# Will this change to a Trainium2 kernel pass its check?

The kernel runs 3 model parts in a row (switch, bloom560, glmedge) on the 8 cores of one Trainium2 chip. It is written with Tile and Bass and kept as a source tree under src/, which a build step joins into one file. The check builds it, runs it in the instruction-level simulator with the race detector on, and compares the outputs with a reference. The source before the change passes.

## The change

~~~diff
--- a/src/bloom560/sections.py
+++ b/src/bloom560/sections.py
@@ -32,11 +32,11 @@
         biases = prepare.biases(k)
         warm(k, 3, 9)
         after(k, k.nc.sync, "zall2_1")
-        load.load_up(k, (6,))
+        load.load_up(k, (3, 4, 5, 6))
         k.dve.wait(k.nc.sync, biases)
         load.load_up(k, (2, 7))
         load.load_row_biases(k)
-        load.load_down(k, range(4))
+        load.load_down(k, range(3))
         attention.attention(k, biases)
 def feed(k):
     nc = k.nc
@@ -52,7 +52,7 @@
         warm(k, 2, 7)
         arrived, *ticks = outproj.project(k)
         k.pe.wait(nc.sync, arrived)
-        late = load.load_down(k, range(4, 8))
+        late = load.load_down(k, range(3, 8))
         k.pe.wait(nc.sync, ticks[1])
         loaded = glm_load.load_gate_up(k) | {"g": gain}
         ready = outproj.norm(k, ticks)
--- a/src/switch/attention.py
+++ b/src/switch/attention.py
@@ -4,29 +4,28 @@
 class Attention(Units):
     units = [(0, i, 1024) for i in range(8)] + [(1, i, 1024) for i in range(4)]
     on_dve = (1, 3, 5, 7, 9)
-    def __init__(self, k, tokens, keys, queries, first_v, ones):
+    def __init__(self, k, tokens, keys, queries, ones):
         super().__init__(k)
         a = k.a
         self.key, self.v = a.k1, a.v1
         self.s, self.p, self.pt, self.nat, self.negm, self.rec, self.back = a.s1, a.p1, a.pt1, a.nat1, a.negm1, a.rec1, a.flip
         self.tokens, self.ones, self.ready = tokens, ones, {0: [*keys, queries]}
-        self.v0 = qkv.values(k, 0, first_v, ones)
-    def second_q(self):
-        self.q1 = qkv.project(self.k, qkv.Q, 1, self.tokens)
+    def first_v(self):
+        self.v0 = qkv.values(self.k, 0, qkv.project_v(self.k, 0, self.tokens, range(3, 4)), self.ones)
+    def second(self):
+        k = self.k
+        k.act.wait(k.nc.tensor, self.v0)
+        self.q1 = qkv.project(k, qkv.Q, 1, self.tokens)
+        self.ready[4] = [qkv.queries(k, 1, self.q1, on_act=True)]
     def second_v(self):
-        self.ready[4] = [qkv.queries(self.k, 1, self.q1, on_act=True)]
-        self.pv1 = qkv.project_v(self.k, 1, self.tokens, range(4))
-    def take_v(self):
         k = self.k
-        self.v1 = qkv.values(k, 1, self.pv1, self.ones)
+        self.v1 = qkv.values(k, 1, qkv.project_v(k, 1, self.tokens, range(4)), self.ones)
         k.act.wait(k.nc.vector, self.ready[4][0][1])
         self.qb = qkv.query_b(k, self.q1)
         self.ready[8] = [(k.dve, self.qb)]
     def score(self, u):
         for counter, tick in self.ready.get(u, ()):
             counter.wait(self.k.nc.tensor, tick)
-        if u == 0:
-            self.k.act.wait(self.k.nc.tensor, self.v0)
         super().score(u)
     def turn(self, u):
         if u == 1:
@@ -49,5 +48,5 @@
         out = mix[0:64, :, 64 * g : 64 * g + 64] if g < 2 else mix[64:128, :, bass.ds(self.k.half * 64, 64)]
         return out.rearrange("p s (b j) -> p b s j", b=2), turned.rearrange("p (b s j) -> p b s j", b=2, s=8)
     def run(self):
-        super().run({0: self.second_q, 1: self.second_v, 2: self.take_v})
+        super().run({0: self.first_v, 1: self.second, 2: self.second_v})
 
--- a/src/switch/outproj.py
+++ b/src/switch/outproj.py
@@ -13,8 +13,7 @@
     for lo, hi in WIDE:
         for r in range(8):
             last = nc.tensor.matmul(a.ps[:, lo:hi], a.got1[:, r, :], a.wo1[:, r, lo:hi], start=False, stop=r == 7)
-            if r == 7 or not ticks:
-                ticks.append(k.pe(last))
+        ticks.append(k.pe(last))
     return ticks
 def select(k, ticks):
     nc, a, pe, act, dve = k.nc, k.a, k.pe, k.act, k.dve
--- a/src/switch/qkv.py
+++ b/src/switch/qkv.py
@@ -32,19 +32,20 @@
     a, v = k.a, k.nc.vector
     k.pe.wait(v, projected)
     return k.dve(v.tensor_scalar_mul(tiles(a.qb1[:], back=True), natural(a.ps[:, bass.ds(k.half * 512 + 3072, 512)]), a.sides[:, 1:2]))
+VALUES = (7, 5)
 def project_v(k, n, tokens, parts):
     nc, a = k.nc, k.a
     for i in parts:
         at = 512 * n + 128 * i
         for t in range(KT):
             tokens.wait(nc.tensor, "out", n, t)
-            last = nc.tensor.matmul(a.bank(1 + 4 * n)[:, 128 * i : 128 * i + 128], a.h1t[:, t, at : at + 128], heads(k, V, t), start=t == 0, stop=t == KT - 1)
+            last = nc.tensor.matmul(a.bank(VALUES[n])[:, 128 * i : 128 * i + 128], a.h1t[:, t, at : at + 128], heads(k, V, t), start=t == 0, stop=t == KT - 1)
     return k.pe(last)
 def values(k, n, projected, ones):
     a, s = k.a, k.nc.scalar
     k.pe.wait(s, projected)
     k.pool.wait(s, ones)
-    v = a.bank(1 + 4 * n).rearrange("p (i c) -> p i c", i=4)
+    v = a.bank(VALUES[n]).rearrange("p (i c) -> p i c", i=4)
     for head, at in ((0, k.half_s * 64), (1, 64 - k.half_s * 64)):
         last = s.copy(a.v1[:, 4 * n : 4 * n + 4, head, 0:64], v[:, :, bass.ds(at, 64)])
     return k.act(last)
--- a/src/switch/sections.py
+++ b/src/switch/sections.py
@@ -22,9 +22,9 @@
         left_out = prepare.zero(k)
         got_x = front.load_x(k, 0)
         got_c = columns.direct(k, a.ga1, "switch_g_a", 6)
-        got_w = qkv.load_w(k, (qkv.K, qkv.Q))
+        got_w = qkv.load_w(k, (qkv.K,))
         got_x |= front.load_x(k, 1)
-        got_w |= qkv.load_w(k, (qkv.V,))
+        got_w |= qkv.load_w(k, (qkv.Q, qkv.V))
         k.find_index()
         got_b = load.load_bias(k)
         load.load_out_projection(k)
@@ -51,16 +51,20 @@
             x.scale(i)
             if i % 2:
                 x.turn(i // 2)
+        x.square(4)
         k.dve.wait(nc.vector, gain)
-        for b in range(3):
-            x.out(0, b)
-        landed(nc.tensor, *got_w.values())
+        x.out(0, 1)
+        x.square(5)
+        x.rstd(2)
+        x.out(0, 0)
+        x.out(0, 2)
+        landed(nc.tensor, got_w[qkv.K])
         first_k = qkv.project(k, qkv.K, 0, x)
+        landed(nc.tensor, got_w[qkv.Q])
         first_q = qkv.project(k, qkv.Q, 0, x)
-        for i in range(4, 8):
-            x.square(i)
-            if i % 2:
-                x.rstd(i // 2)
+        x.square(6)
+        x.square(7)
+        x.rstd(3)
         for i in range(4, 8):
             x.scale(i)
             if i % 2:
@@ -68,9 +72,10 @@
         keys = [qkv.keys(k, 0, first_k, on_act=True)]
         for b in range(3):
             x.out(1, b)
-        first_v = qkv.project_v(k, 0, x, range(1))
+        landed(nc.tensor, got_w[qkv.V])
+        qkv.project_v(k, 0, x, range(2))
         second_k = qkv.project(k, qkv.K, 1, x)
-        first_v = qkv.project_v(k, 0, x, range(1, 4))
+        qkv.project_v(k, 0, x, range(2, 3))
         k.dve.wait(nc.scalar, sides)
         queries = qkv.queries(k, 0, first_q, on_act=True)
         keys.append(qkv.keys(k, 1, second_k, on_act=False))
@@ -78,7 +83,7 @@
             nc.vector.wait_ge(*ticket)
         k.pool.wait(nc.vector, zeros)
         k.pool.wait(nc.tensor, late)
-        attention.Attention(k, x, keys, queries, first_v, ones).run()
+        attention.Attention(k, x, keys, queries, ones).run()
         warm(k, 0, 4)
 def dispatch(k):
     a = k.a
@@ -95,9 +100,7 @@
         k.dve(k.nc.vector.tensor_copy(a.gm1f[:], a.gm1[:]))
         outproj.begin(k)
         touch(k, pe="wo1", act="sent", dve="h1", bank=6)
-        arrived, *ticks = outproj.project(k)
-        k.pe.wait(k.nc.sync, arrived)
-        bloom_load.load_up(k, (0, 1))
+        ticks = outproj.project(k)
         outproj.select(k, ticks)
         finished(k, k.act, "sent")
         finished(k, k.dve, "sent")
@@ -120,7 +123,7 @@
         k.pe.wait(nc.sync, arrived)
         got_down = load.load_expert(k, "down")
         bloom_load.load_out_projection(k)
-        bloom_load.load_up(k, (3, 4, 5))
+        bloom_load.load_up(k, (0, 1))
         aside = prepare.alongside(k)
         hid = experts.gate_up(k, ready, aside)
         for _ in aside:
~~~

## Review

The diff moves the section-0 value projection to a bank chosen by VALUES = (7, 5) in src/switch/qkv.py and issues its parts from several places. This look starts from that hunk: which PSUM banks do project, project_v, keys and queries use, and which engine reads each of them?

~~~text
$ cat -n src/switch/qkv.py | sed -n '1,60p'
1	import concourse.bass as bass
2	from src.common.kernel import ACTF
3	from src.switch.config import KT
4	Q, K, V = range(3)
5	def natural(half):
6	    return half.rearrange("p (i t q) -> p t q i", i=4, q=32)
7	def tiles(half, back=False):
8	    x = half.rearrange("p (t u) -> p t u", t=4)
9	    return (x[:, :, ::-1] if back else x).rearrange("p t (q i) -> p t q i", i=4)
10	def load_w(k, names):
11	    a, ins = k.a, k.ins
12	    return {m: k.stream.load(a.w_raw, a.w_raw[:, m, :, :], ins[f"switch_w_{'qkv'[m]}"][:, :].rearrange("(p k) c -> p k c", p=128)) for m in names}
13	def heads(k, m, t):
14	    return k.a.w_raw[:, m, t, bass.ds(k.half_t * 64, 128)]
15	def project(k, m, n, tokens):
16	    nc, a = k.nc, k.a
17	    for t in range(KT):
18	        tokens.wait(nc.tensor, "out", n, t)
19	        last = nc.tensor.matmul(a.bank({Q: 6, K: 2}[m] + n), heads(k, m, t), a.h1t[:, t, 512 * n : 512 * n + 512], start=t == 0, stop=t == KT - 1)
20	    return k.pe(last)
21	def keys(k, n, projected, on_act):
22	    nc, out, in_ = k.nc, tiles(k.a.k1[:, 512 * n : 512 * n + 512]), natural(k.a.bank(2 + n))
23	    eng, c, copy = (nc.scalar, k.act, nc.scalar.copy) if on_act else (nc.vector, k.dve, nc.vector.tensor_copy)
24	    k.pe.wait(eng, projected)
25	    return c, c(copy(out, in_))
26	def queries(k, n, projected, on_act):
27	    nc, out, in_, own = k.nc, tiles(k.a.qa1[:, 512 * n : 512 * n + 512], back=True), natural(k.a.bank(6 + n)), k.a.sides[:, 0:1]
28	    eng, c = (nc.scalar, k.act) if on_act else (nc.vector, k.dve)
29	    k.pe.wait(eng, projected)
30	    return c, c(eng.activation(out, in_, ACTF.Copy, scale=own) if on_act else eng.tensor_scalar_mul(out, in_, own))
31	def query_b(k, projected):
32	    a, v = k.a, k.nc.vector
33	    k.pe.wait(v, projected)
34	    return k.dve(v.tensor_scalar_mul(tiles(a.qb1[:], back=True), natural(a.ps[:, bass.ds(k.half * 512 + 3072, 512)]), a.sides[:, 1:2]))
35	def project_v(k, n, tokens, parts):
36	    nc, a = k.nc, k.a
37	    for i in parts:
38	        at = 512 * n + 128 * i
39	        for t in range(KT):
40	            tokens.wait(nc.tensor, "out", n, t)
41	            last = nc.tensor.matmul(a.bank(1 + 4 * n)[:, 128 * i : 128 * i + 128], a.h1t[:, t, at : at + 128], heads(k, V, t), start=t == 0, stop=t == KT - 1)
42	    return k.pe(last)
43	def values(k, n, projected, ones):
44	    a, s = k.a, k.nc.scalar
45	    k.pe.wait(s, projected)
46	    k.pool.wait(s, ones)
47	    v = a.bank(1 + 4 * n).rearrange("p (i c) -> p i c", i=4)
48	    for head, at in ((0, k.half_s * 64), (1, 64 - k.half_s * 64)):
49	        last = s.copy(a.v1[:, 4 * n : 4 * n + 4, head, 0:64], v[:, :, bass.ds(at, 64)])
50	    return k.act(last)
~~~

The lines showed project on bank 6+n for Q and 2+n for K, and the value banks 1 and 5; the change puts V of section 0 on bank 7, which is also the Q bank of section 1. From the second hunk in src/switch/attention.py: what is the order of first_v, score, turn and run, and which base class runs the steps?

~~~text
$ cat -n src/switch/attention.py | sed -n '1,54p'
1	import concourse.bass as bass
2	from src.common.softmax import Units
3	from src.switch import qkv
4	class Attention(Units):
5	    units = [(0, i, 1024) for i in range(8)] + [(1, i, 1024) for i in range(4)]
6	    on_dve = (1, 3, 5, 7, 9)
7	    def __init__(self, k, tokens, keys, queries, first_v, ones):
8	        super().__init__(k)
9	        a = k.a
10	        self.key, self.v = a.k1, a.v1
11	        self.s, self.p, self.pt, self.nat, self.negm, self.rec, self.back = a.s1, a.p1, a.pt1, a.nat1, a.negm1, a.rec1, a.flip
12	        self.tokens, self.ones, self.ready = tokens, ones, {0: [*keys, queries]}
13	        self.v0 = qkv.values(k, 0, first_v, ones)
14	    def second_q(self):
15	        self.q1 = qkv.project(self.k, qkv.Q, 1, self.tokens)
16	    def second_v(self):
17	        self.ready[4] = [qkv.queries(self.k, 1, self.q1, on_act=True)]
18	        self.pv1 = qkv.project_v(self.k, 1, self.tokens, range(4))
19	    def take_v(self):
20	        k = self.k
21	        self.v1 = qkv.values(k, 1, self.pv1, self.ones)
22	        k.act.wait(k.nc.vector, self.ready[4][0][1])
23	        self.qb = qkv.query_b(k, self.q1)
24	        self.ready[8] = [(k.dve, self.qb)]
25	    def score(self, u):
26	        for counter, tick in self.ready.get(u, ()):
27	            counter.wait(self.k.nc.tensor, tick)
28	        if u == 0:
29	            self.k.act.wait(self.k.nc.tensor, self.v0)
30	        super().score(u)
31	    def turn(self, u):
32	        if u == 1:
33	            self.k.act.wait(self.k.nc.tensor, self.v1)
34	        super().turn(u)
35	    def mix(self, u):
36	        if u == 0:
37	            self.k.act.wait(self.k.nc.tensor, self.v1)
38	            self.k.dve.wait(self.k.nc.tensor, self.qb)
39	        super().mix(u)
40	    def q(self, head, tile):
41	        return (self.k.a.qb1 if head else self.k.a.qa1)[:, 128 * tile : 128 * tile + 128]
42	    def bias(self, head, tile, n):
43	        table, at = (self.k.a.bias_b, 128 * (3 - tile)) if head else (self.k.a.bias_a, 128 * (7 - tile))
44	        return table[:, at : at + n]
45	    def weights(self, p, j):
46	        return p[:, 512 * (j // 4) + j % 4 : 512 * (j // 4) + 512 : 4]
47	    def sent(self, g, turned):
48	        mix = self.k.a.mix1
49	        out = mix[0:64, :, 64 * g : 64 * g + 64] if g < 2 else mix[64:128, :, bass.ds(self.k.half * 64, 64)]
50	        return out.rearrange("p s (b j) -> p b s j", b=2), turned.rearrange("p (b s j) -> p b s j", b=2, s=8)
51	    def run(self):
52	        super().run({0: self.second_q, 1: self.second_v, 2: self.take_v})
~~~

The lines showed run passing steps 0 to 2 to the Units base class in src/common/softmax.py, with v0 awaited by the tensor engine before score 0 and v1 before turn 1 and mix 0. Following that import: which banks do score, turn and mix write, and when do the steps run between them?

~~~text
$ cat -n src/common/softmax.py | sed -n '1,80p'
1	from src.common.arena import BF
2	from src.common.kernel import ACTF, ALU, chain
3	NARROW = ((slice(0, 65), slice(0, 64), 64), (slice(65, 130), slice(0, 64), 64))
4	WIDE = ((slice(0, 128), slice(0, 64), 64), (slice(2, 130), slice(63, 127), 127))
5	class Units:
6	    key = v = s = p = pt = nat = negm = rec = back = None
7	    units = on_dve = ()
8	    columns = NARROW
9	    def __init__(self, k):
10	        self.k, self.t = k, {}
11	    def score(self, u):
12	        k, nc, (head, tile, n) = self.k, self.k.nc, self.units[u]
13	        if u >= 2:
14	            k.dve.wait(nc.tensor, self.t["max", u - 2])
15	        out = k.a.bank(2 * (u % 2), 2)
16	        for x in range(0, n, 512):
17	            last = nc.tensor.matmul(out[:, x : min(n, x + 512)], self.q(head, tile), self.key[:, x : min(n, x + 512)], start=True, stop=True)
18	        self.t["score", u] = k.pe(last)
19	    def maximum(self, u):
20	        k, v, (head, tile, n) = self.k, self.k.nc.vector, self.units[u]
21	        k.pe.wait(v, self.t["score", u])
22	        if u >= 2:
23	            k.act.wait(v, self.t["exp", u - 2])
24	        self.t["max", u] = k.dve(v.tensor_tensor_reduce(
25	            out=self.s[:, u % 2, 0:n], in0=k.a.bank(2 * (u % 2), 2)[:, 0:n], in1=self.bias(head, tile, n), scale=-1.0, scalar=3.0e38,
26	            op0=ALU.add, op1=ALU.min, accum_out=self.negm[:, u : u + 1],
27	        ))
28	    def exp(self, u):
29	        k, s, n = self.k, self.k.nc.scalar, self.units[u][2]
30	        k.dve.wait(s, self.t["max", u])
31	        if u >= 2:
32	            k.pe.wait(s, self.t["turn", u - 2])
33	        self.t["exp", u] = k.act(s.activation(self.p[:, u % 2, 0:n], self.s[:, u % 2, 0:n], ACTF.Exp, bias=self.negm[:, u : u + 1], scale=-1.0))
34	    def turn(self, u):
35	        k, nc, n = self.k, self.k.nc, self.units[u][2]
36	        k.act.wait(nc.tensor, self.t["exp", u])
37	        if u >= 2:
38	            counter, tick = self.t["copy", u - 2]
39	            counter.wait(nc.tensor, tick)
40	        for j in range(n // 128):
41	            last = nc.tensor.transpose(k.a.bank(4 + u % 2, dtype=BF)[:, 128 * j : 128 * j + 128], self.weights(self.p[:, u % 2, :], j), k.a.ident[:])
42	        self.t["turn", u] = k.pe(last)
43	    def copy(self, u):
44	        k, nc, n = self.k, self.k.nc, self.units[u][2]
45	        eng, c, copy = (nc.vector, k.dve, nc.vector.tensor_copy) if u in self.on_dve else (nc.scalar, k.act, nc.scalar.copy)
46	        k.pe.wait(eng, self.t["turn", u])
47	        if u >= 2:
48	            k.pe.wait(eng, self.t["mix", u - 2])
49	        self.t["copy", u] = c, c(copy(self.pt[:, u % 2, 0:n], k.a.bank(4 + u % 2, dtype=BF)[:, 0:n]))
50	    def mix(self, u):
51	        k, nc, (head, _, n) = self.k, self.k.nc, self.units[u]
52	        counter, tick = self.t["copy", u]
53	        counter.wait(nc.tensor, tick)
54	        if u % 4 == 0 and u >= 8:
55	            k.dve.wait(nc.tensor, self.t["sent", u // 4 - 2])
56	        taken = self.columns[head][0]
57	        out, v = k.a.bank(6 + u // 4 % 2)[:, 128 * (u % 4) :][:, 0 : taken.stop - taken.start], self.v[:].rearrange("p j h e -> p j (h e)")
58	        self.t["mix", u] = k.pe(chain(nc, out, ((self.pt[:, u % 2, 128 * j : 128 * j + 128], v[:, j, taken]) for j in range(n // 128))))
59	    def normalize(self, g):
60	        k, v, (_, own, total) = self.k, self.k.nc.vector, self.columns[self.units[4 * g][0]]
61	        out = k.a.bank(6 + g % 2).rearrange("p (u e) -> p u e", u=4)
62	        k.pe.wait(v, self.t["mix", 4 * g + 3])
63	        k.dve.wait(v, k.dve(v.reciprocal(self.rec[:, 0:4], out[:, :, total])))
64	        self.t["nat", g] = k.dve(v.tensor_tensor(self.nat[:], out[:, :, own], self.rec[:, 0:4].unsqueeze(2).broadcast_to([128, 4, 64]), op=ALU.mult))
65	    def send(self, g):
66	        k, nc = self.k, self.k.nc
67	        k.dve.wait(nc.tensor, self.t["nat", g])
68	        turned = k.a.bank(6 + g % 2, dtype=BF)[0:64, 0:512]
69	        for u in range(4):
70	            last = nc.tensor.transpose(turned[:, 128 * u : 128 * u + 128], self.nat[:, u, :], self.back[:])
71	        k.pe.wait(nc.vector, k.pe(last))
72	        out, in_ = self.sent(g, turned)
73	        self.t["sent", g] = k.dve(nc.vector.tensor_copy(out, in_))
74	    def run(self, beside=None):
75	        n = len(self.units)
76	        for step in range(n + 5):
77	            if step < n:
78	                self.score(step)
79	                self.maximum(step)
80	            if 1 <= step <= n:
~~~

Lines 15, 41 and 57 place scores on banks 0 to 3, turns on 4 and 5, mixes on 6 and 7. Line 80 breaks off inside run. Where in a step do turn, copy, mix and the beside callbacks run, so that first_v, second and second_v can be placed against score 1, turn 0, turn 1 and mix 0?

~~~text
$ cat -n src/common/softmax.py | sed -n '74,100p'
74	    def run(self, beside=None):
75	        n = len(self.units)
76	        for step in range(n + 5):
77	            if step < n:
78	                self.score(step)
79	                self.maximum(step)
80	            if 1 <= step <= n:
81	                self.exp(step - 1)
82	            if 2 <= step <= n + 1:
83	                self.turn(step - 2)
84	                self.copy(step - 2)
85	            if 3 <= step <= n + 2:
86	                self.mix(step - 3)
87	            if step % 4 == 3 and step >= 7:
88	                self.normalize(step // 4 - 1)
89	            if step % 4 == 0 and step >= 8:
90	                self.send(step // 4 - 2)
91	            if step in (beside or {}):
92	                beside[step]()
~~~

Lines 76 to 92 showed the callback runs last in each step, so first_v follows score 0, second follows score 1 and second_v precedes turn 1 and mix 0. Six hunks of the diff are in src/switch/sections.py. Which engines, banks and loads does the reordered front use, and which waits stand ahead of each load?

~~~text
$ cat -n src/switch/sections.py | sed -n '12,91p'
12	        k, "switch_attention",
13	        pe="ps ident zeros x1all h1t w_raw qa1 qb1 k1 p1 pt1 v1 nat1 flip",
14	        act="ps x1all junk_s r1 ga1f h1t qa1 k1 sides v1 s1 negm1 p1 pt1",
15	        dve="ps ga1 ga1f x1all junk_v r1 h1t side sides k1 qa1 qb1 bias_a bias_b s1 negm1 pt1 rec1 nat1 mix1",
16	        pool=constants.ALL + " gx2 bx2 wext2 v1 mix1",
17	    ):
18	        nc.scalar.preload_act_table_set(LN_EXP)
19	        ident, filled, late = constants.build(k)
20	        ones = k.pool(nc.gpsimd.memset(a.v1[:, :, :, 64:65], 1.0))
21	        zeros = k.pool(nc.gpsimd.memset(a.mix1[:], 0.0))
22	        left_out = prepare.zero(k)
23	        got_x = front.load_x(k, 0)
24	        got_c = columns.direct(k, a.ga1, "switch_g_a", 6)
25	        got_w = qkv.load_w(k, (qkv.K, qkv.Q))
26	        got_x |= front.load_x(k, 1)
27	        got_w |= qkv.load_w(k, (qkv.V,))
28	        k.find_index()
29	        got_b = load.load_bias(k)
30	        load.load_out_projection(k)
31	        load.load_own_tokens(k)
32	        route.load_gates(k)
33	        columns.direct(k, a.gm1, "switch_g_m", 6)
34	        load.load_expert(k, "gate")
35	        load.load_expert(k, "up")
36	        bloom_load.load_qkv(k, left_out)
37	        bloom_load.load_vectors(k)
38	        columns.load_turned(k)
39	        x = front.Tokens(k, got_x)
40	        sides = constants.sides(k, filled)
41	        k.pool.wait(nc.tensor, filled)
42	        warm(k, 3, 7)
43	        for i in range(4):
44	            x.square(i)
45	            if i % 2:
46	                x.rstd(i // 2)
47	        nc.vector.wait_ge(*got_c)
48	        gain = k.dve(nc.vector.tensor_copy(a.ga1f[:], a.ga1[:]))
49	        k.dve.wait(nc.scalar, gain)
50	        for i in range(4):
51	            x.scale(i)
52	            if i % 2:
53	                x.turn(i // 2)
54	        k.dve.wait(nc.vector, gain)
55	        for b in range(3):
56	            x.out(0, b)
57	        landed(nc.tensor, *got_w.values())
58	        first_k = qkv.project(k, qkv.K, 0, x)
59	        first_q = qkv.project(k, qkv.Q, 0, x)
60	        for i in range(4, 8):
61	            x.square(i)
62	            if i % 2:
63	                x.rstd(i // 2)
64	        for i in range(4, 8):
65	            x.scale(i)
66	            if i % 2:
67	                x.turn(i // 2)
68	        keys = [qkv.keys(k, 0, first_k, on_act=True)]
69	        for b in range(3):
70	            x.out(1, b)
71	        first_v = qkv.project_v(k, 0, x, range(1))
72	        second_k = qkv.project(k, qkv.K, 1, x)
73	        first_v = qkv.project_v(k, 0, x, range(1, 4))
74	        k.dve.wait(nc.scalar, sides)
75	        queries = qkv.queries(k, 0, first_q, on_act=True)
76	        keys.append(qkv.keys(k, 1, second_k, on_act=False))
77	        for ticket in got_b:
78	            nc.vector.wait_ge(*ticket)
79	        k.pool.wait(nc.vector, zeros)
80	        k.pool.wait(nc.tensor, late)
81	        attention.Attention(k, x, keys, queries, first_v, ones).run()
82	        warm(k, 0, 4)
83	def dispatch(k):
84	    a = k.a
85	    with section(
86	        k, "switch_dispatch",
87	        pe="ps ident selg compact xo got1 wo1 sel h1 rhl zeros below mown mexp ones mall blocks nrowb",
88	        act="ps zeros junk_s rr",
89	        dve="ps gown gownf mown rank sel pos16 selg gall mall mine mexp nrow nrowb cnt ncmax row16 same16 counti gm1 gm1f val compact count comb expand h1 rr rhl",
90	    ):
91	        route.sender(k)
~~~

This continues from the last two hunks of the diff in src/switch/sections.py, which drop the wait on arrived and the load of up slices 0 and 1 from dispatch and place that load in a later section. What waits and loads surround both places, and what does arrived stand for there?

~~~text
$ cat -n src/switch/sections.py | sed -n '84,145p'
84	    a = k.a
85	    with section(
86	        k, "switch_dispatch",
87	        pe="ps ident selg compact xo got1 wo1 sel h1 rhl zeros below mown mexp ones mall blocks nrowb",
88	        act="ps zeros junk_s rr",
89	        dve="ps gown gownf mown rank sel pos16 selg gall mall mine mexp nrow nrowb cnt ncmax row16 same16 counti gm1 gm1f val compact count comb expand h1 rr rhl",
90	    ):
91	        route.sender(k)
92	        route.counts(k)
93	        finished(k, k.dve, "flag")
94	        constants.build_rows(k)
95	        k.dve(k.nc.vector.tensor_copy(a.gm1f[:], a.gm1[:]))
96	        outproj.begin(k)
97	        touch(k, pe="wo1", act="sent", dve="h1", bank=6)
98	        arrived, *ticks = outproj.project(k)
99	        k.pe.wait(k.nc.sync, arrived)
100	        bloom_load.load_up(k, (0, 1))
101	        outproj.select(k, ticks)
102	        finished(k, k.act, "sent")
103	        finished(k, k.dve, "sent")
104	        route.turn(k, route.receiver(k))
105	def expert(k):
106	    nc, a = k.nc, k.a
107	    with section(
108	        k, "switch_experts",
109	        pe="ps sent_in compact hc w_e_gate w_e_up hid1 w_e_down expand eo zeros",
110	        act="ps zeros gm1f hc relu1 eo back wraw2 ga2f wqkv2",
111	        dve="ps gm1f hc relu1 hid1 eo back alibi2 slope2 ga2 gx2 gm2 bm2 ga2f gx2f gm2f bm2f wqkv2 wext2",
112	        pool="hid1 alibi2",
113	    ):
114	        touch(k, pe="compact", act="hc relu1", dve="hid1")
115	        warm(k, 5, 2)
116	        tail = k.pool(nc.gpsimd.memset(a.hid1[:, :, experts.SLOTS :], 0.0))
117	        arrived = k.pe.n + 1
118	        ready = experts.compaction(k)
119	        warm(k, 5, 3)
120	        k.pe.wait(nc.sync, arrived)
121	        got_down = load.load_expert(k, "down")
122	        bloom_load.load_out_projection(k)
123	        bloom_load.load_up(k, (3, 4, 5))
124	        aside = prepare.alongside(k)
125	        hid = experts.gate_up(k, ready, aside)
126	        for _ in aside:
127	            pass
128	        experts.expand(k, hid, experts.down(k, hid, tail, got_down))
~~~

Lines 43 to 73 showed the old front order, and lines 98 to 100 that arrived guards the up load in dispatch, while lines 117 to 123 guard the later one. Hazards: bank 7 and banks 0 and 1 against Tokens, the split landed waits, the memory of up slices 0, 1, 3, 4, 5 and down slice 3, the ticks. From front.Tokens at line 39: which banks and waits do square, rstd, scale, turn and out have?

~~~text
$ cat -n src/switch/front.py | sed -n '1,75p'
1	from src.common.arena import BF
2	from src.common.kernel import ACTF
3	from src.common.norm import mean_square
4	from src.switch.config import D, EPS, KT
5	TURNED = (0, 4, 5)
6	def load_x(k, half):
7	    x, got = k.ins["switch_x"][512 * half : 512 * half + 512, :].rearrange("(p i) f -> p i f", i=4), {}
8	    for i in (0, 2):
9	        ticket = k.stream.load(k.a.x1all, k.a.x1all[:, 4 * half + i : 4 * half + i + 2, :], x[:, i : i + 2, :])
10	        got |= {4 * half + i: ticket, 4 * half + i + 1: ticket}
11	    return got
12	class Tokens:
13	    def __init__(self, k, got):
14	        self.k, self.got, self.ticks = k, got, {}
15	    def wait(self, engine, *key):
16	        counter, tick = self.ticks[key]
17	        counter.wait(engine, tick)
18	    def square(self, i):
19	        nc, a = self.k.nc, self.k.a
20	        eng, c, junk = (nc.scalar, self.k.act, a.junk_s) if i % 2 else (nc.vector, self.k.dve, a.junk_v)
21	        eng.wait_ge(*self.got[i])
22	        if i >= 2:
23	            self.wait(eng, "square", i - 2)
24	        self.ticks["square", i] = c, c(mean_square(nc, eng, junk[:], a.x1all[:, i, :], D, a.r1[:, i : i + 1]))
25	    def rstd(self, j):
26	        a, s, act = self.k.a, self.k.nc.scalar, self.k.act
27	        r = a.r1[:, 2 * j : 2 * j + 2]
28	        for i in (2 * j, 2 * j + 1):
29	            self.wait(s, "square", i)
30	        act.wait(s, act(s.activation(r, r, ACTF.Ln, bias=EPS)))
31	        self.ticks["rstd", j] = act, act(s.activation(r, r, ACTF.Exp, scale=-0.5))
32	    def scale(self, i):
33	        x, v = self.k.a.x1all[:, i, :], self.k.nc.vector
34	        self.wait(v, "rstd", i // 2)
35	        self.ticks["scale", i] = self.k.dve, self.k.dve(v.tensor_scalar_mul(x, x, self.k.a.r1[:, i : i + 1]))
36	    def turn(self, j):
37	        a, nc, n = self.k.a, self.k.nc, j // 2
38	        for i in (2 * j, 2 * j + 1):
39	            self.wait(nc.tensor, "scale", i)
40	        for c in range(KT):
41	            if j == 2:
42	                self.wait(nc.tensor, "out", 0, c | 1)
43	            for i in (2 * j, 2 * j + 1):
44	                at = 512 * (c % 2) + 128 * (i % 4)
45	                last = nc.tensor.transpose(a.bank(TURNED[c // 2], dtype=BF)[:, at : at + 128], a.x1all[:, i, c::KT], a.ident[:])
46	            if j % 2 and c % 2:
47	                self.ticks["turned", n, c // 2] = self.k.pe, self.k.pe(last)
48	    def out(self, n, b):
49	        a, nc = self.k.a, self.k.nc
50	        eng, counter = (nc.scalar, self.k.act) if b == 1 else (nc.vector, self.k.dve)
51	        self.wait(eng, "turned", n, b)
52	        for c in (2 * b, 2 * b + 1):
53	            out, in_, g = a.h1t[:, c, 512 * n : 512 * n + 512], a.bank(TURNED[b], dtype=BF)[:, 512 * (c % 2) :][:, 0:512], a.ga1f[:, c : c + 1]
54	            self.ticks["out", n, c] = counter, counter(eng.activation(out, in_, ACTF.Copy, scale=g) if b == 1 else eng.tensor_scalar_mul(out, in_, g))
~~~

The lines showed Tokens on banks 0, 4 and 5, squares alternating DVE and ACT, rstd awaiting both squares and scale awaiting rstd. Still open is the memory of the up and down slices that the diff moves between sections: up slices in the last hunk of src/switch/sections.py, down slice 3 in src/bloom560/sections.py. From the diff's package src/switch: where does its placement lie?

~~~text
$ cat -n src/switch/plan.py | sed -n '1,75p'
1	from src.common.arena import A0, BF, F32, I32, WD2, WU2, stack
2	from src.switch.config import SLOTS
3	E0 = WD2
4	N0 = WU2 + 37_376
5	PLAN = {
6	    **stack(E0, ("w_e_gate", [6, 1536], BF), ("w_e_up", [6, 1536], BF), ("w_e_down", [12, 768], BF), end=WU2),
7	    **stack(N0, ("w_raw", [3, 6, 192], BF)),
8	    **stack(N0 + 11_520, ("wo1", [8, 768], BF), end=WU2 + 65_536),
9	    **stack(WU2 + 28_672, ("xo", [768], BF)),
10	    **stack(WU2 + 30_720, ("bias_a", [1920], BF), ("bias_b", [1408], BF), end=N0),
11	    **stack(A0, ("x1all", [8, 768], BF), ("h1t", [6, 1024], BF)),
12	    **stack(A0, ("s1", [2, 1024], F32), ("p1", [2, 1024], BF), ("pt1", [2, 1024], BF), ("nat1", [4, 64], BF)),
13	    **stack(A0 + 24_576, ("qa1", [1024], BF), ("k1", [1024], BF), ("v1", [8, 2, 65], BF), ("qb1", [512], BF), ("mix1", [8, 128], BF), ("got1", [8, 128], BF)),
14	    **stack(
15	        A0 + 35_872,
16	        ("sel", [2, 128], BF), ("comb", [2, 128], BF), ("compact", [2, 256], BF), ("expand", [2, 2, 128], BF),
17	        ("sent_in", [2, 768], BF), ("back_in", [2, 768], BF),
18	    ),
19	    **stack(WU2 + 21_504, ("junk_v", [768], BF), ("junk_s", [768], BF)),
20	    **stack(
21	        A0,
22	        ("h1", [768], BF), ("sent", [2, 768], BF), ("hc", [6, SLOTS], BF), ("hid1", [12, 192], BF), ("eo", [2, 768], BF),
23	        ("back", [2, 768], BF), ("relu1", [2, SLOTS], F32), end=A0 + 22_016,
24	    ),
25	    **stack(
26	        A0 + 48_160,
27	        ("r1", [8], F32), ("negm1", [12], F32), ("rec1", [4], F32), ("rr", [8], F32), ("rhl", [2], BF), end=A0 + 48_640,
28	    ),
29	}
30	FALLBACK = stack(
31	    A0 + 18_912,
32	    ("fh", [768], BF), ("ft", [6, 128], BF), ("facc", [768], F32), ("fw", [2, 6, 128], BF), ("fd", [768], BF), ("frelu", [128], F32),
33	    ("fhid", [128], BF), ("fgate", [1], F32), ("fterm", [2, 768], BF), end=A0 + 35_872,
34	)
35	ROUTE = stack(
36	    WU2 + 61_184,
37	    ("count", [256], F32),
38	    ("pos16", [2, 16], F32),
39	    ("row16", [2], F32),
40	    ("counti", [256], I32),
41	    ("gown", [8], BF), ("gownf", [8], F32), ("gall", [8, 8], BF), ("mown", [8], BF), ("mall", [8, 8], BF), ("mine", [8], BF), ("mexp", [8, 16], BF),
42	    ("rank", [8], F32), ("val", [2, 2], F32), ("nrow", [2], F32), ("nrowb", [2], BF), ("cnt", [64], F32), ("selg", [2, 128], BF), ("ncmax", [12], F32), ("flag", [2], I32), end=WU2 + 65_536,
43	)
~~~

Lines 11 and 12 stack x1all and h1t, then s1, p1, pt1 and nat1, from the same base A0: 8x768x2 = 12288 bytes precede h1t, and 8192+4096 = 12288 precede pt1, so copy 0 may overwrite h1t while second_v reads it. From the import on line 1: does stack place tiles consecutively in bytes, as that sum supposes?

~~~text
$ cat -n src/common/arena.py | sed -n '1,75p'
1	from concourse import mybir
2	BF, F32, I32 = mybir.dt.bfloat16, mybir.dt.float32, mybir.dt.int32
3	SIZE = {BF: 2, F32: 4, I32: 4}
4	BYTES = 210_944
5	W0 = 0
6	WD2, WU2, WO2, WQ2 = 0, 65_536, 131_072, 147_456
7	A0 = 158_208
8	C0 = 206_848
9	def nbytes(free, dtype):
10	    n = SIZE[dtype]
11	    for x in free:
12	        n *= x
13	    return n
14	class Arena:
15	    def __init__(self, tc, *plans):
16	        nc = tc.nc
17	        nc.alloc_sbuf_tensor("arena", [128, BYTES], mybir.dt.uint8)
18	        base = nc.sbuf_base - BYTES
19	        self.plan = {}
20	        for plan in plans:
21	            for name, (offset, free, dtype) in plan.items():
22	                assert name not in self.plan and offset % 32 == 0 and offset + nbytes(free, dtype) <= BYTES, name
23	                self.plan[name] = (offset, free, dtype)
24	                setattr(self, name, nc.alloc_sbuf_tensor_at(name, [128, *free], dtype, offset=base + offset))
25	        self.ps = nc.alloc_psum_tensor("ps", [128, 4096], F32)
26	    def first_column(self, name):
27	        column = getattr(self, name)[:]
28	        while len(column.shape) > 2:
29	            column = column[:, 0]
30	        return column[:, 0:1]
31	    def bank(self, b, n=1, dtype=F32):
32	        view = self.ps[:, 512 * b : 512 * (b + n)]
33	        return view if dtype == F32 else view.bitcast(dtype)
34	def stack(base, *items, end=BYTES):
35	    plan, at = {}, base
36	    for name, free, dtype in items:
37	        plan[name] = (at, free, dtype)
38	        at += -(-nbytes(free, dtype) // 32) * 32
39	    assert at <= end, (items[-1][0], at, end)
40	    return plan
~~~

Yes: stack places tiles consecutively at 32-byte rounding, and each name is a separate tensor in one arena, so pt1 covers the first two tiles of h1t. What does the library's simulator say of the race detector and of reads of memory now owned by another tensor?

~~~text
$ grep -rnE 'race.?detect|[Rr]ace condition|data race|RaceDetect|uninitiali[sz]ed|stale read|alloc_sbuf_tensor_at' lib/concourse
(library or docs, not printed)
~~~

Still open from the diff's load_up, load_down, ticks and split landed: where are these defined and called over src/, and which lines place the up and down slices?

~~~text
$ grep -rnE 'load_up|load_down|def landed|ticks\[|\*ticks|WU2,|WD2,|w_up2|w_down2|def select|def norm\(|outproj\.(project|begin|select|norm)' src
src/bloom560/sections.py:35:        load.load_up(k, (6,))
src/bloom560/sections.py:37:        load.load_up(k, (2, 7))
src/bloom560/sections.py:39:        load.load_down(k, range(4))
src/bloom560/sections.py:51:        outproj.begin(k)
src/bloom560/sections.py:53:        arrived, *ticks = outproj.project(k)
src/bloom560/sections.py:55:        late = load.load_down(k, range(4, 8))
src/bloom560/sections.py:56:        k.pe.wait(nc.sync, ticks[1])
src/bloom560/sections.py:58:        ready = outproj.norm(k, ticks)
src/bloom560/sections.py:64:        glm_load.load_down(k)
src/bloom560/mlp.py:11:            act.wait(nc.tensor, ticks[g - 4])
src/bloom560/mlp.py:29:            k.act.wait(nc.tensor, ticks[m // 4])
src/bloom560/front.py:5:def norm(k, first, rest):
src/bloom560/plan.py:1:from src.common.arena import A0, BF, F32, W0, WD2, WO2, WQ2, WU2, stack
src/bloom560/outproj.py:23:def norm(k, ticks):
src/bloom560/outproj.py:27:        pe.wait(v, ticks[i])
src/bloom560/attention.py:14:            for counter, tick in self.projections[c].ticks[m]:
src/bloom560/attention.py:43:        1: one.turn, 3: lambda: two.project(K, one.ticks[K]), 4: lambda: two.project(Q),
src/bloom560/attention.py:44:        5: lambda: two.project(V, two.ticks[K]), 6: lambda: two.turn(two.ticks[Q]),
src/bloom560/load.py:25:def load_up(k, chunks):
src/bloom560/load.py:30:def load_down(k, chunks):
src/bloom560/qkv.py:16:            self.ticks[V] = [(k.act, k.act(s.activation(a.vt2[:, cols], bank, ACTF.Identity, bias=a.bias2[:, 2:3])))]
src/bloom560/qkv.py:20:            self.ticks[K] = [(k.dve, k.dve(v.tensor_scalar(a.k2[:, cols], bank, a.bias2[:, 1:2], None, op0=ALU.add)))]
src/bloom560/qkv.py:24:        self.ticks[Q] = [(k.act, one), (k.dve, two)]
src/bloom560/qkv.py:27:        for counter, tick in (*free, *self.ticks[V]):
src/bloom560/qkv.py:34:        self.ticks[TURNED] = [(k.act, k.act(nc.scalar.copy(out, vt.rearrange("p (i h e) -> p i h e", i=4, h=2))))]
src/switch/experts.py:27:            dve.wait(nc.tensor, ticks[m - 4])
src/switch/experts.py:32:            dve.wait(s, ticks[m - 2])
src/switch/sections.py:96:        outproj.begin(k)
src/switch/sections.py:98:        arrived, *ticks = outproj.project(k)
src/switch/sections.py:100:        bloom_load.load_up(k, (0, 1))
src/switch/sections.py:101:        outproj.select(k, ticks)
src/switch/sections.py:123:        bloom_load.load_up(k, (3, 4, 5))
src/switch/front.py:16:        counter, tick = self.ticks[key]
src/switch/front.py:24:        self.ticks["square", i] = c, c(mean_square(nc, eng, junk[:], a.x1all[:, i, :], D, a.r1[:, i : i + 1]))
src/switch/front.py:31:        self.ticks["rstd", j] = act, act(s.activation(r, r, ACTF.Exp, scale=-0.5))
src/switch/front.py:35:        self.ticks["scale", i] = self.k.dve, self.k.dve(v.tensor_scalar_mul(x, x, self.k.a.r1[:, i : i + 1]))
src/switch/front.py:47:                self.ticks["turned", n, c // 2] = self.k.pe, self.k.pe(last)
src/switch/front.py:54:            self.ticks["out", n, c] = counter, counter(eng.activation(out, in_, ACTF.Copy, scale=g) if b == 1 else eng.tensor_scalar_mul(out, in_, g))
src/switch/plan.py:1:from src.common.arena import A0, BF, F32, I32, WD2, WU2, stack
src/switch/outproj.py:19:def select(k, ticks):
(49 lines in all)
~~~

Lines 53 to 56 of src/bloom560/sections.py unpack a project from an outproj not read, and line 25 of src/bloom560/load.py defines load_up; the slice placement was not shown. From src/common/kernel.py, imported by src/common/softmax.py: does a counter's wait or a stream load add any order beyond its one semaphore value?

~~~text
$ grep -rnE 'class |def |wait_ge|then_inc|return|dma_start|alloc_semaphore' src/common/kernel.py
7:class Kernel:
8:    def __init__(self, tc, ins, outs, arena):
17:    def find_index(self):
20:def src(ap, offset, *dims):
21:    return bass.AP(ap, offset, [list(d) for d in dims])
22:def chain(nc, out, pairs):
26:    return last
~~~

The last lines did not show how a counter waits; they name class Kernel with __init__ and find_index, and the functions src and chain. Copy 0 awaits turn 0, and the moved second_v reads h1t after turn 0. Still open are the memory of the moved up and down slices, the stream's semaphores, and the ticks. Does the run report a data race on that overlap?

## Verdict

1. The change moves project_v(1) from beside[1] (second_v) to beside[2]. softmax.py:83-92 issues turn 0 and copy 0 before beside[2].
2. Memory: plan.py:11-12 and arena.py:34-40 start both stacks at A0. h1t starts at 8*768*2 = 12288. pt1 starts at 2*1024*4 + 2*1024*2 = 12288. Half 0 of pt1, 1024*2 = 2048 bytes, is exactly h1t tile t=0.
3. Before: the tensor engine projected V of section 1 in step 1, ahead of turn 0 in step 2. Copy 0 waits for turn 0 (softmax.py:46), so the reads of h1t were finished.
4. Now: copy 0 runs on ACT (u=0 is not in on_dve) once turn 0 is done, and overwrites h1t t=0. The tensor engine, after turn 0, reads h1t[:, 0, 512:1024] in project_v. Its waits there are on "out" ticks; none is on copy 0. Mix 0, which does wait for it, comes in step 3. The accesses are unordered: the hazard likely fires.
5. Bank 7: V0 is read by values, and second waits v0 before Q1 writes it; this pair closes. An earlier user of bank 7 was not searched for.
6. Bank 5: turn 1 waits v1 (attention.py:31-34), which closes it. Part 3 of V0 and Q1 precede turn 0, so copy 0 is ordered after their h1t reads.
7. Open: slice memory, stream semaphores, outproj ticks. Step 4 weighs most: likely a data race.

Forecast: data race.

## The check

~~~text
tile_stack_switch_bloom560_glmedge.py: 40 modules, 1618 lines
E   concourse.bass_interp.WorkerRaceCondition: Worker process crashed during simulation: 1 (exit code 1), 2 (exit code 1), 3 (exit code 1), 4 (exit code 1), 5 (exit code 1), 6 (exit code 1), 7 (exit code 1), 8 (exit code 1)
E   Worker 1 raised bass_rust.RaceCondition: Single-core race (core 0)
E   WRITE(timed_kernel/pt1_122) without proper synchronization with prior op READ(timed_kernel/h1t_119) which is PE instruction #118, but this WRITE is only synchronized with PE instructions through #117.
E   Prior Instruction I-640 :  PE Matmult out=[dt.float32@ps_set+2560:[[4096, 128], [1, 128]]] in=[dt.bfloat16@timed_kernel/w_raw_113_set:R[PE_tmp_7337][[3456, 128], [1, 128]], dt.bfloat16@timed_kernel/h1t_119_set+512:[[6144, 128], [1, 128]]] start_tensor_calc=True stop_tensor_calc=False tile_size=(128, 128) tile_position=(0, 0)  layer=timed_kernel
E   Current Instruction I-639 : ACT TensorCopy wait:S[pe]>=17 out=[dt.bfloat16@timed_kernel/pt1_122_set:[[2048, 128], [1, 1024]]] in=[dt.bfloat16@ps_set+4096:[[8192, 128], [1, 1024]]]  update:S[act]++1 layer=timed_kernel
E   Prior READ AP: PhysicalAccessPattern(ap=[[6144, 128], [1, 128]], offset=512, dtype=dt.bfloat16, dynamic_ap_info=None, memref='timed_kernel/h1t_119', memsetref='timed_kernel/h1t_119_set', shape_register=None, bass_ap=None)
E   Current WRITE AP: PhysicalAccessPattern(ap=[[2048, 128], [1, 1024]], offset=0, dtype=dt.bfloat16, dynamic_ap_info=None, memref='timed_kernel/pt1_122', memsetref='timed_kernel/pt1_122_set', shape_register=None, bass_ap=None)
E   Shadow view of prior READ:255
E   Shadow view of current WRITE:289
E   Prior Instruction Traceback:
E     File "test_sim_stack_switch_bloom560_glmedge.py", line 1161, in test_tile_stack_switch_bloom560_glmedge
E       _rtest()
E     File "test_sim_stack_switch_bloom560_glmedge.py", line 867, in test_tile_stack_switch_bloom560_glmedge
E       _ret = tile_stack_switch_bloom560_glmedge_kernel(tc, ins, outs)
E     File "src/main.py:29, in tile_stack_switch_bloom560_glmedge_kernel
E       schedule__run(k)
E     File "src/schedule.py:10, in schedule__run
E       switch_sections__attend(k)
E     File "src/switch/sections.py:86, in switch_sections__attend
E       switch_attention__Attention(k, x, keys, queries, ones).run()
E     File "src/switch/attention.py:51, in run
E       super().run({0: self.first_v, 1: self.second, 2: self.second_v})
E     File "src/common/softmax.py:92, in run
E       beside[step]()
E     File "src/switch/attention.py:22, in second_v
E       self.v1 = switch_qkv__values(k, 1, switch_qkv__project_v(k, 1, self.tokens, range(4)), self.ones)
E     File "src/switch/qkv.py:42, in switch_qkv__project_v
E       last = nc.tensor.matmul(a.bank(switch_qkv__VALUES[n])[:, 128 * i : 128 * i + 128], a.h1t[:, t, at : at + 128], switch_qkv__heads(k, switch_qkv__V, t), start=t == 0, stop=t == switch_config__KT - 1)
E   Current Instruction Traceback:
E     File "test_sim_stack_switch_bloom560_glmedge.py", line 1161, in test_tile_stack_switch_bloom560_glmedge
E       _rtest()
E     File "test_sim_stack_switch_bloom560_glmedge.py", line 867, in test_tile_stack_switch_bloom560_glmedge
E       _ret = tile_stack_switch_bloom560_glmedge_kernel(tc, ins, outs)
E     File "src/main.py:29, in tile_stack_switch_bloom560_glmedge_kernel
E       schedule__run(k)
E     File "src/schedule.py:10, in schedule__run
E       switch_sections__attend(k)
E     File "src/switch/sections.py:86, in switch_sections__attend
E       switch_attention__Attention(k, x, keys, queries, ones).run()
E     File "src/switch/attention.py:51, in run
...
E     File "src/common/softmax.py:49, in copy
E       self.t["copy", u] = c, c(copy(self.pt[:, u % 2, 0:n], k.a.bank(4 + u % 2, dtype=common_arena__BF)[:, 0:n]))
E   caused by RuntimeError: in instruction I-639: OpDebugInfo(OpDebugInfoData { op_name: None, tensorizer_id: None, filename: Some("tile_stack_switch_bloom560_glmedge.py"), lineno: Some(408), bass_funcname: Some("common_softmax__Units.copy"), kernel_name: Some("test_tile_stack_switch_bloom560_glmedge:timed_kernel"), 
E   (The other workers' errors are in this exception's `raised`, and on stderr.)
1 failed
~~~

## Finding the cause

Yes: the run reports a race between the write of pt1 by copy 0 and the read of h1t by project_v in second_v, as src/common/softmax.py:49 and src/switch/qkv.py:42 in the traceback show. Left open before were the moved slices; from load_up at line 25 of src/bloom560/load.py: how do load_up and load_down issue their loads?

~~~text
$ cat -n src/bloom560/load.py | sed -n '1,45p'
1	from src.common import columns
2	from src.common.kernel import src
3	def load_qkv(k, zeros):
4	    st, a, ins = k.stream, k.a, k.ins
5	    k.pool.wait(k.nc.sync, zeros)
6	    for i, name in enumerate("qkv"):
7	        w = ins[f"bloom560_w_{name}"]
8	        st.load(a.wraw2, a.wraw2[:, i, :, :], w[0:768, :].rearrange("(p k) c -> p k c", p=128))
9	        st.load(a.wext2, a.wext2[0:42, i, :, :], w[768:1020, :].rearrange("(p k) c -> p k c", p=42))
10	        st.load(a.wext2, a.wext2[42:43, i, 0:4, :], w[1020:1024, :].rearrange("(p k) c -> p k c", p=1))
11	    for ext, name in ((a.gx2, "bloom560_g_a"), (a.bx2, "bloom560_b_a")):
12	        columns.direct(k, ext, name, 6, first=768, rows=42)
13	        st.load(ext, ext[42:43, 0:4], ins[name][1020:1024].rearrange("(p k) -> p k", p=1))
14	def load_vectors(k):
15	    st, a, ins = k.stream, k.a, k.ins
16	    for tile, name in ((a.ga2, "bloom560_g_a"), (a.ba2, "bloom560_b_a")):
17	        columns.direct(k, tile, name, 6)
18	    for tile, name in ((a.gm2, "bloom560_g_m"), (a.bm2, "bloom560_b_m")):
19	        columns.direct(k, tile, name, 8)
20	    st.load(a.slope2, a.slope2[:], src(ins["bloom560_slope"], 0, (0, 128), (1, 2)))
21	def load_out_projection(k):
22	    w = k.ins["bloom560_w_o"][:, :].rearrange("(k p) c -> p k c", p=128)
23	    for i in range(0, 8, 4):
24	        k.stream.load(k.a.wo2, k.a.wo2[:, i : i + 4, :], w[:, i : i + 4, :])
25	def load_up(k, chunks):
26	    w = k.ins["bloom560_w_up"][:, :].rearrange("(p k) f -> p k f", p=128)
27	    for c in chunks:
28	        tile = getattr(k.a, f"wu2_{c}")
29	        k.stream.load(tile, tile[:], w[:, c, :])
30	def load_down(k, chunks):
31	    w = k.ins["bloom560_w_down"][:, :].rearrange("(c k p) f -> c p k f", p=128, k=4)
32	    tiles = {c: getattr(k.a, f"wd2_{c}") for c in chunks}
33	    return {c: k.stream.load(tile, tile[:], w[c, :, :, :]) for c, tile in tiles.items()}
34	def load_row_biases(k):
35	    for i, name in enumerate(("b_o", "b_down")):
36	        k.stream.load(k.a.brow2, k.a.brow2[0:1, i, :], k.ins[f"bloom560_{name}"][:].unsqueeze(0))
~~~

This look starts from the changed calls in src/bloom560/sections.py, the first file of the diff. Which waits stand ahead of load_up (3, 4, 5, 6), load_down over range(3) and load_down over range(3, 8), and where are their tickets awaited?

~~~text
$ cat -n src/bloom560/sections.py | sed -n '14,70p'
14	        act="ps zeros y0b mv2 z2t",
15	        dve="y0b st2 mv2 z2 qa2 qb2 v2",
16	    ):
17	        touch(k, pe="comb", act="z2t", dve="y0b z2")
18	        k.act.wait(k.nc.scalar, k.act(k.nc.scalar.activation(k.a.y0b[:, 767:768], k.a.zeros[:, 0:1], ACTF.Copy)))
19	        front.norm(k, *combine.combine(k))
20	        finished(k, k.dve, "z2t", "ps")
21	        prepare.pad(k)
22	def attend(k):
23	    with section(
24	        k, "bloom_attention",
25	        pe="ps ident vrows wraw2 ba2 wext2 bx2 wqkv2 zall2_0 zall2_1 vt2 qa2 qb2 k2 p2 pt2 v2 nat2 zeros",
26	        act="ps zeros bias2 qa2 vt2 v2 s2 negm2 p2 pt2",
27	        dve="ps cols bias2 qb2 k2 alibi2 negm2 s2 pt2 rec2 nat2 mix2",
28	        pool="strip3 zall2_1 seen",
29	    ):
30	        glm_front.constants(k)
31	        touch(k, pe="wqkv2", act="qa2 vt2 v2 p2", dve="k2 qb2 s2 mix2")
32	        biases = prepare.biases(k)
33	        warm(k, 3, 9)
34	        after(k, k.nc.sync, "zall2_1")
35	        load.load_up(k, (3, 4, 5, 6))
36	        k.dve.wait(k.nc.sync, biases)
37	        load.load_up(k, (2, 7))
38	        load.load_row_biases(k)
39	        load.load_down(k, range(3))
40	        attention.attention(k, biases)
41	def feed(k):
42	    nc = k.nc
43	    with section(
44	        k, "bloom_mlp",
45	        pe="ps zeros ones brow2 ident y0b got2 wo2 z3 h3t hid2 y1b " + " ".join(f"wd2_{i}" for i in range(8)),
46	        act="ps zeros mv2 shift2 z3 h3t gm2f bm2f hid2 cols r3",
47	        dve="g3 g3f w3u",
48	    ):
49	        gain = glm_load.load_gain(k)
50	        touch(k, pe="wo2 wu2_0 wu2_3 wu2_6 wu2_2 wu2_7 wd2_0 wd2_1", act="hid2", dve="z3 h3t")
51	        outproj.begin(k)
52	        warm(k, 2, 7)
53	        arrived, *ticks = outproj.project(k)
54	        k.pe.wait(nc.sync, arrived)
55	        late = load.load_down(k, range(3, 8))
56	        k.pe.wait(nc.sync, ticks[1])
57	        loaded = glm_load.load_gate_up(k) | {"g": gain}
58	        ready = outproj.norm(k, ticks)
59	        glm_front.own_rows(k)
60	        finished(k, k.dve, "own3")
61	        gelu = mlp.up(k, ready)
62	        finished(k, k.pe, *(f"wu2_{i}" for i in range(8)))
63	        k.pe.wait(nc.sync, k.pe.n)
64	        glm_load.load_down(k)
65	        nc.scalar.preload_act_table_set(LN_EXP)
66	        glm_mlp.fold(k, loaded, "gate", range(8))
67	        done = mlp.down(k, gelu, late)
68	        warm(k, 3, 10)
69	        glm_front.scale(k, *glm_front.round_rows(k, done))
70	        finished(k, k.dve, *"ps st2 mv2 shift2 z3 h3t gm2f bm2f junk3 r3 strip3 w3g z4".split())
~~~

This look starts from the ticks hunk of src/switch/outproj.py in the diff. How many ticks does select take, and does dropping the first one leave its indices matched to the two wide halves?

~~~text
$ cat -n src/switch/outproj.py | sed -n '1,50p'
1	from src.common.arena import BF
2	from src.common.kernel import ACTF, ALU
3	from src.common.norm import mean_square
4	from src.common.warm import warm
5	from src.switch.config import D, EPS
6	WIDE = ((0, 512), (512, 768))
7	def begin(k):
8	    for lo, hi in WIDE:
9	        k.nc.tensor.matmul(k.a.ps[:, lo:hi], k.a.ident[:], k.a.xo[:, lo:hi], start=True, stop=False)
10	def project(k):
11	    nc, a = k.nc, k.a
12	    ticks = []
13	    for lo, hi in WIDE:
14	        for r in range(8):
15	            last = nc.tensor.matmul(a.ps[:, lo:hi], a.got1[:, r, :], a.wo1[:, r, lo:hi], start=False, stop=r == 7)
16	        ticks.append(k.pe(last))
17	    return ticks
18	def select(k, ticks):
19	    nc, a, pe, act, dve = k.nc, k.a, k.pe, k.act, k.dve
20	    v, s = nc.vector, nc.scalar
21	    pe.wait(s, ticks[0])
22	    squared = act(mean_square(nc, s, a.junk_s[:, 0:512], a.ps[:, 0:512], D, a.rr[:, 0:1]))
23	    act.wait(v, squared)
24	    cast = [dve(v.tensor_copy(a.h1[:, 0:512], a.ps[:, 0:512]))]
25	    pe.wait(v, ticks[1])
26	    cast.append(dve(v.tensor_copy(a.h1[:, 512:D], a.ps[:, 512:D])))
27	    dve.wait(s, cast[1])
28	    act.wait(v, act(mean_square(nc, s, a.junk_s[:, 512:D], a.ps[:, 512:D], D, a.rr[:, 1:2])))
29	    dve.wait(s, dve(v.tensor_scalar(a.rr[:, 0:1], a.rr[:, 0:1], a.rr[:, 1:2], EPS, op0=ALU.add, op1=ALU.add)))
30	    act.wait(s, act(s.activation(a.rr[:, 0:1], a.rr[:, 0:1], ACTF.Ln)))
31	    rstd = act(s.activation(a.rr[:, 0:1], a.rr[:, 0:1], ACTF.Exp, scale=-0.5))
32	    for (lo, hi), tick in zip(WIDE, cast):
33	        dve.wait(nc.tensor, tick)
34	        for h in range(2):
35	            last = nc.tensor.matmul(a.ps[:, 1024 * (h + 1) + lo : 1024 * (h + 1) + hi], a.sel[:, h, :], a.h1[:, lo:hi], start=True, stop=True)
36	    pe(last)
37	    act.wait(v, rstd)
38	    dve.wait(v, dve(v.tensor_copy(a.rhl[:, 0:1], a.rr[:, 0:1])))
39	    dve.wait(nc.tensor, dve(v.tensor_tensor(a.rhl[:, 1:2], a.rr[:, 0:1], a.rhl[:, 0:1], op=ALU.subtract)))
40	    for h in range(2):
41	        last = nc.tensor.matmul(a.bank(6)[:, 2 * h : 2 * h + 2], a.sel[:, h, :], a.rhl[:], start=True, stop=True)
42	    pe.wait(v, pe(last))
43	    copied = dve(v.tensor_copy(a.rr[:, 2:6], a.bank(6)[:, 0:4]))
44	    dve.wait(v, copied)
45	    dve.wait(nc.tensor, copied)
46	    warm(k, 6, 9)
47	    terms = a.rr[:, 2:6].rearrange("p (h t) -> p h t", t=2)
48	    scaled = dve(v.tensor_tensor(a.rr[:, 6:8], terms[:, :, 0], terms[:, :, 1], op=ALU.add))
49	    for eng, c, h in ((s, act, 0), (v, dve, 1)):
50	        dve.wait(eng, scaled)
~~~

This look starts from import line 1 of src/bloom560/plan.py, which names WD2 and WU2. Where do the up and down slices lie in bytes?

~~~text
$ cat -n src/bloom560/plan.py | sed -n '1,45p'
1	from src.common.arena import A0, BF, F32, W0, WD2, WO2, WQ2, WU2, stack
2	PLAN = {
3	    **{f"wd2_{c}": (WD2 + 8192 * c, [4, 1024], BF) for c in range(8)},
4	    **{f"wu2_{c}": (WU2 + 8192 * c, [4096], BF) for c in range(8)},
5	    **stack(WO2, ("wo2", [8, 1024], BF)),
6	    **stack(WQ2, ("wraw2", [3, 6, 128], BF), ("wqkv2", [6, 3, 128], BF), end=A0),
7	    **stack(WU2 + 16_384, ("wext2", [3, 6, 128], BF), end=WU2 + 21_504),
8	    **stack(W0 + 40_960, ("s2", [2, 1024], F32), ("p2", [2, 1024], BF), ("pt2", [2, 1024], BF), end=W0 + 57_344),
9	    **stack(W0 + 57_344, ("alibi2", [2, 1024], F32), end=WU2),
10	    **stack(
11	        A0,
12	        ("y0b", [768], BF), ("z2", [768], BF), ("z2t", [2, 6, 64], BF), ("qa2", [1024], BF), ("qb2", [1024], BF), ("k2", [1024], BF),
13	        ("vt2", [1024], BF), ("v2", [8, 2, 65], BF), ("nat2", [4, 64], BF), end=A0 + 22_016,
14	    ),
15	    **stack(A0 + 22_016, ("zall2_0", [8, 6, 64], BF), ("zall2_1", [8, 6, 64], BF), ("mix2", [8, 128], BF), ("got2", [8, 128], BF)),
16	    **stack(A0 + 22_016, ("hid2", [32, 128], BF), ("h3t", [8, 128], BF), ("z3", [1024], BF)),
17	    **stack(A0 + 38_944, ("y1b", [1024], BF), ("brow2", [2, 1024], BF), end=A0 + 45_088),
18	    **stack(
19	        A0 + 47_136,
20	        ("slope2", [2], BF), ("ga2", [6], BF), ("ba2", [6], BF), ("gx2", [6], BF), ("bx2", [6], BF), ("ga2f", [6], F32), ("gx2f", [6], F32),
21	        ("gm2", [8], BF), ("bm2", [8], BF), ("gm2f", [8], F32), ("bm2f", [8], F32), ("negm2", [16], F32), ("rec2", [8], F32), ("bias2", [4], F32), ("st2", [4, 6], F32), ("mv2", [2], F32), ("shift2", [1], F32), end=A0 + 48_160,
22	    ),
23	}
~~~

The lines showed up slices 8192 bytes apart at WU2, two ticks for select, and load_down returning tickets that mlp.down receives as late. Slice 3 is now late too. From line 67 of src/bloom560/sections.py: does mlp.down await the late ticket of slice 3, and how does mlp.up read the up slices?

~~~text
$ cat -n src/bloom560/mlp.py | sed -n '1,45p'
1	from src.bloom560.config import FT, KT
2	from src.bloom560.outproj import HALVES, row_bias
3	from src.common.columns import turned
4	from src.common.kernel import ACTF
5	def up(k, ready):
6	    nc, a, pe, act, s = k.nc, k.a, k.pe, k.act, k.nc.scalar
7	    ticks = []
8	    for g in range(FT // 4):
9	        bank = a.bank(3 + g % 4)
10	        if g >= 4:
11	            act.wait(nc.tensor, ticks[g - 4])
12	        for m in range(4 * g, 4 * g + 4):
13	            for t in range(KT):
14	                if g == 0:
15	                    ready[t][0].wait(nc.tensor, ready[t][1])
16	                w = getattr(a, f"wu2_{t}")
17	                last = nc.tensor.matmul(bank[:, 128 * (m % 4) : 128 * (m % 4) + 128], w[:, 128 * m : 128 * m + 128], a.h3t[:, t, :], start=t == 0, stop=t == KT - 1)
18	        pe.wait(s, pe(last))
19	        for m in range(4 * g, 4 * g + 4):
20	            last = s.activation(a.hid2[:, m, :], bank[:, 128 * (m % 4) : 128 * (m % 4) + 128], ACTF.Gelu_apprx_tanh, bias=turned(a, "bloom560_b_up", m))
21	        ticks.append(act(last))
22	    return ticks
23	def down(k, ticks, late):
24	    nc, a = k.nc, k.a
25	    done = []
26	    for lo, hi in HALVES:
27	        row_bias(k, 1, lo)
28	        for m in range(FT):
29	            k.act.wait(nc.tensor, ticks[m // 4])
30	            if lo == 0 and m % 4 == 0 and m // 4 in late:
31	                nc.tensor.wait_ge(*late[m // 4])
32	            w = getattr(a, f"wd2_{m // 4}")
33	            last = nc.tensor.matmul(a.ps[:, lo:hi], a.hid2[:, m, :], w[:, m % 4, lo:hi], start=False, stop=m == FT - 1, skip_group_check=True)
34	        done.append(k.pe(last))
35	    return done
~~~

Lines 30 and 31 of src/bloom560/mlp.py await each late ticket before its slice is used, so slice 3 is covered. The stream's semaphores were not read and stay open. The patch puts the section-1 value projection back ahead of turn 0, behind the new Q projection. Does the check then pass, with no further race?

The RaceCondition names the ACT TensorCopy of Units.copy (src/common/softmax.py:49) writing pt1 and the PE matmul of project_v (src/switch/qkv.py:42) reading h1t. The copy waits for PE 117, the matmul belongs to PE 118. In src/switch/plan.py:11-12 h1t and pt1 both begin 12288 bytes after A0, so pt1 half 0 is h1t tile 0. In step 2 run issues turn 0 and copy 0, then beside[2]. The change put project_v(1) into second_v at beside[2], behind turn 0, while it stood at beside[1] before, ahead of turn 0. The patch projects V of section 1 at the end of second, in step 1, so the wait of copy 0 on turn 0 covers those reads again; values stays in step 2.

~~~diff
--- a/src/switch/attention.py
+++ b/src/switch/attention.py
@@ -17,9 +17,10 @@
         k.act.wait(k.nc.tensor, self.v0)
         self.q1 = qkv.project(k, qkv.Q, 1, self.tokens)
         self.ready[4] = [qkv.queries(k, 1, self.q1, on_act=True)]
+        self.pv1 = qkv.project_v(k, 1, self.tokens, range(4))
     def second_v(self):
         k = self.k
-        self.v1 = qkv.values(k, 1, qkv.project_v(k, 1, self.tokens, range(4)), self.ones)
+        self.v1 = qkv.values(k, 1, self.pv1, self.ones)
         k.act.wait(k.nc.vector, self.ready[4][0][1])
         self.qb = qkv.query_b(k, self.q1)
         self.ready[8] = [(k.dve, self.qb)]
~~~

The race between pt1 and h1t should be gone, because every section-1 value matmul then precedes turn 0 on the tensor engine. The check will likely pass; the remaining risk is the stream's semaphores with the reordered loads, which were not read.

~~~text
tile_stack_switch_bloom560_glmedge.py: 40 modules, 1619 lines
Relative error of output 0 in the simulator: 4.361e-03
Relative error of output 1 in the simulator: 7.084e-03
Relative error of output 2 in the simulator: 8.276e-03
1 passed
~~~

The fix was run again with one part left out at a time (lines of the changed kernel):
- src/switch/attention.py:20: needed; without it: E   AttributeError: 'switch_attention__Attention' object has no attribute 'pv1'
- src/switch/attention.py:22: needed; without it: E   concourse.bass_interp.WorkerRaceCondition: Worker process crashed during simulation: 1 (exit code 1), 2 (exit code 1), 3 (exit code 1), 4 (exit code 1), 5 (exit code 1), 6 (exit code 1), 7 (exit c

## Why

In src/switch/plan.py:11-12, pt1 and h1t both begin 12288 bytes after A0, so the first half of pt1 lies on tile 0 of h1t. Copy 0 (src/common/softmax.py:43-49) writes that half on ACT after waiting for turn 0 on PE. The change moved the section-1 value projection from beside[1] to beside[2], so PE issued its reads of h1t after turn 0, outside that wait. The run raised RaceCondition: the write of pt1 was synchronized with PE through #117, the read of h1t was #118. With the projection moved back into step 1 and values left in step 2, the check passed.

In these runs, the wait of copy 0 on turn 0 protected h1t where the section-1 value projection preceded turn 0 on PE, and failed to where it followed.

Read before the verdict: src/switch/qkv.py:1-60, src/switch/attention.py:1-54, src/common/softmax.py:1-80, src/common/softmax.py:74-100, src/switch/sections.py:12-91, src/switch/sections.py:84-145, src/switch/front.py:1-75, src/switch/plan.py:1-75, src/common/arena.py:1-75.
